# Will this change to a Trainium2 kernel pass its check?

The kernel runs 3 model parts in a row (t5enc, olmod, granited) on the 8 cores of one Trainium2 chip. It is written with Tile and Bass and kept as a source tree under src/, which a build step joins into one file. The check builds it, runs it in the instruction-level simulator with the race detector on, and compares the outputs with a reference. The source before the change passes.

## The change

~~~diff
--- a/src/granited/plan.py
+++ b/src/granited/plan.py
@@ -2,9 +2,9 @@
 from src.common.spans import A, B, C, D, E, F, G, H, I, J, K, L, M, N, O, Q, S
 from src.granited.config import BATCH, KT_PITCH
 PLACES = {
-    "kc": places(8192, K.at, I.at),
-    "wq": places(8192, K.at + 8192, D.at),
-    "wo": places(8192, K.at + 16384, B.at + 8192),
+    "kc": places(8192, D.at, I.at),
+    "wq": places(8192, K.at + 16384, K.at),
+    "wo": places(8192, K.at + 8192, B.at + 8192),
     "wk": place(G.at, 2048),
     "wv": place(G.at + 2048, 2048),
     "vc": place(G.at + 4096, 8192),
@@ -13,6 +13,7 @@
     "gains": place(H.end - 192, 192),
     "gain_g_a": place(H.end - 1216, 1024),
     "own_half": place(H.end - 1280, 64),
+    "angles_wide": place(H.end - 1792, 512),
     "wgu": places(16384, L.at, F.at, A.at, A.at + 16384),
     "wd": places(8192, F.at + 16384, M.at, C.at, C.at + 8192),
 }
@@ -23,7 +24,6 @@
     {
         "kt": 2 * BATCH * KT_PITCH, "rot_q0": 256, "rot_q1": 256, "rot_k": 256, "mask": 64, "ones_d": 256, "eps": 32, "angles": 128,
         "keep": 256, "swap": 256, "cos_sin": 32, "rot_full": 256, "rep_m": 256, "xt_in": 1024, "x_own": 512,
-        "angles_wide": 512,
     },
 )
 PLACES |= pack(
--- a/src/olmod/config.py
+++ b/src/olmod/config.py
@@ -19,7 +19,7 @@
 NT = 4
 NR = NG // NT
 NEG = -(2.0**100)
-WARM_A, WARM_B, WARM_Z, WARM_X = 6, 16, 6, 3
+WARM_A, WARM_B, WARM_Z, WARM_X = 2, 4, 6, 3
 def input_shard_spec():
     cols, own, cache = (None, EVERY), (EVERY,), (None, EVERY, None, None)
     return {
--- a/src/olmod/inputs.py
+++ b/src/olmod/inputs.py
@@ -2,13 +2,13 @@
 from src.common.types import BF16, D, F32, P
 from src.olmod.config import B, DC, FL, HD, HL, NG, NJ, NL
 PIECE = 4 * KIB
-EARLY = 8
 def load_list(k):
-    k.kc, k.vc, k.wg, k.wu = [], [], [], []
+    k.kc, k.vc, k.wg, k.wu = [], [], [None] * DC, [None] * DC
     k.wd, k.wd_tiles = [[None] * 4 for _ in range(2)], [[], []]
     units = [("w", lambda: _projections(k))]
-    units += [(which, lambda which=which, g=g: _cache(k, which, g)) for which in "kv" for g in range(NG)]
-    units.insert(1 + NG + EARLY, ("out", lambda: _out(k)))
+    units += [("k", lambda g=g: _cache(k, "k", g)) for g in range(NG)]
+    units += [("out", lambda: _out(k))]
+    units += [("v", lambda g=g: _cache(k, "v", g)) for g in range(NG)]
     units += [("mlp", lambda n=n: _mlp(k, n)) for n in range(4)]
     units += [("down", lambda: _down(k)), ("down", lambda: _last_down(k))]
     return LoadList(k.stream, k.name, units, PIECE)
@@ -37,7 +37,7 @@
     loads = []
     for place, chunks in (("gate", k.wg), ("up", k.wu)):
         t = k.sb(place, [P, 4, FL], BF16, slot=n)
-        chunks += [t[:, c, :] for c in range(4)]
+        chunks[4 * n : 4 * n + 4] = [t[:, c, :] for c in range(4)]
         loads.append(Load(t, by_partition(k.ins[f"w_{place}"], DC)[:, 4 * n : 4 * n + 4, :]))
     return loads
 def _down_rows(k):
--- a/src/olmod/plan.py
+++ b/src/olmod/plan.py
@@ -1,29 +1,33 @@
 from src.common.arena import pack, place, places
-from src.common.spans import A, B, C, D, E, F, G, H, I, J, K, L, M, N, O, Q, S
+from src.common.spans import A, B, C, D, E, F, H, I, J, K, L, M, N, O, Q, S
 from src.olmod.config import NG
 PAGE = 4096
 def _pages(span):
     return [span.at + PAGE * g for g in range(span.size // PAGE)]
-_KEYS = _pages(L) + _pages(D) + _pages(F)
-_VALUES = _pages(G)[:1] + _pages(B) + _pages(G)[1:] + _pages(K)[:4]
-assert len(_KEYS) == len(_VALUES) == NG
+_KEYS = _pages(L) + _pages(K) + _pages(D)
+assert len(_KEYS) == NG
 PLACES = {
-    "wqkv": place(K.at, 8192, 3),
+    "wqkv": places(8192, I.at, N.at, M.at),
     "k": places(PAGE, *_KEYS),
-    "v": places(PAGE, *_VALUES),
-    "kt": place(A.at, PAGE, 6),
+    "v": places(PAGE, *_KEYS),
+    "kt": place(F.at, PAGE, 6),
     "wo": place(I.at, 8192),
     "z_mine": place(I.at + PAGE, PAGE),
-    "gate": places(8192, _KEYS[0], _KEYS[4], _KEYS[8], K.at + 16384),
-    "up": places(8192, _KEYS[2], _KEYS[6], _KEYS[10], M.at),
+    "gate": places(8192, F.at, F.at + 16384, L.at, K.at),
+    "up": places(8192, F.at + 8192, M.at, L.at + 8192, K.at + 8192),
     "down": place(A.at, 8192, 3),
-    "down_f": place(_VALUES[1], PAGE),
-    "down_q": place(_VALUES[2], 2048, 2),
-    "x1n": place(_VALUES[3], PAGE),
-    "res": place(_VALUES[4], 2048),
-    "sg": place(_VALUES[5], PAGE),
+    "down_f": place(B.at, PAGE),
+    "down_q": place(B.at + PAGE, 2048, 2),
+    "x1n": place(B.at + 2 * PAGE, PAGE),
+    "res": place(B.at + 3 * PAGE, 2048),
+    "sg": place(B.at + 4 * PAGE, PAGE),
     "xn": place(J.at, PAGE),
     "gains": place(S.end - 1024, 1024),
+    "e": place(N.at, 4352),
+    "et": place(N.at + 4352, 3264),
+    "x1t": place(N.at, 1536),
+    "mt_all": place(N.at + 1536, 1536),
+    "junk": place(N.at + 3072, 256, 2),
 }
 PLACES |= pack(
     [C.whole], {"ss_all": 384, "a_all": 4096, "b_all": 4160, "z_all": 4096, "d_all": 2080, "a_mine": 512, "b_mine": 544, "ss_m": 32}
@@ -36,12 +40,11 @@
     },
 )
 PLACES |= pack(
-    [O.whole, N.whole, E.whole, (S.at, S.end - 1024)],
+    [(O.at, O.at + 3072), (S.at, S.end - 1024), (E.at + 3072, E.end)],
     {
         "xt": 1536, "sq": 384, "ss_mine": 384, "qkg": 768, "vn": 512, "ss_row": 32, "ss_junk": 384, "scales": 32, "mx": 32, "m": 32,
-        "nb": 32, "sums": 32, "den": 32, "diag_den": 384, "rden": 384, "mixt": 192, "e": 4352, "et": 3264, "mt_all": 1536,
-        "x1t": 1536, "d_mine": 544, "ss_a": 32, "r_a": 32, "diag": 96, "ss_parts": 32, "hid": (1024, 2), "hidt": (384, 2),
-        "junk": (256, 2),
+        "nb": 32, "sums": 32, "den": 32, "diag_den": 384, "rden": 384, "mixt": 192, "d_mine": 544, "ss_a": 32, "r_a": 32, "diag": 96,
+        "ss_parts": 32, "hid": (1024, 2), "hidt": (384, 2),
     },
 )
 BANKS = {
--- a/src/olmod/stages.py
+++ b/src/olmod/stages.py
@@ -32,40 +32,46 @@
 def project(k):
     transpose_x(k)
     project_qk(k)
+    k.loads.take()
     k.exchange.stack_row(k.ss_all, k.ss_mine)
-def attend(k):
+def attend(k, idle):
     build_rotation(k)
     rotate_qk(k)
     kt = {}
     for g in range(NG):
         kt[g] = keys_transpose(k, g)
+        k.loads.take()
         if g == 2:
             open_scores(k)
         if g == NT - 1:
             project_v(k)
-        if g % NT == NT - 1:
-            k.loads.take()
         if g % NT == 0 and g:
             scores(k, g // NT - 1, kt)
     row_scales(k)
     scores(k, NR - 1, kt)
     k.loads.take(2)
     softmax(k)
+    idle()
     transpose_weights(k)
     for g in range(NG):
         weighted_values(k, g)
         if g == 3:
             denominators(k)
-    k.loads.take()
+        if g in (NT - 1, 2 * NT - 1):
+            k.loads.take()
     mix_to_rows(k)
     k.exchange.gather_rows(k.a_all, k.a_mine, B)
-def feed_forward(k):
+def feed_forward(k, idle, behind_loads):
     ex = k.exchange
     build_gains(k)
+    idle()
     warm_pe(k, WARM_A, k.zeros, ring="tp")
     output_projection(k)
     ex.gather_rows(k.b_all, k.b_mine, B)
     residual_on_pe(k)
+    idle()
+    k.loads.take(2)
+    behind_loads()
     warm_pe(k, WARM_B, k.zeros, ring="tp")
     warm_pe(k, WARM_X, k.zeros, k.b_all[:].bitcast(BF16)[:, 0, :8], ring="tp")
     first_residual(k)
--- a/src/schedule.py
+++ b/src/schedule.py
@@ -26,14 +26,12 @@
     t5enc.start(enc)
     t5enc.open_attention(enc)
     t5enc.attend(enc)
-    t5enc.feed_forward(enc)
-    encoder_to_olmo(enc, olmo)
+    t5enc.feed_forward(enc, lambda: olmo.loads.take(behind=enc.last_mm))
+    idle = encoder_to_olmo(enc, olmo)
     olmod.project(olmo)
-    olmo.loads.until("mlp")
-    olmod.attend(olmo)
+    olmod.attend(olmo, idle)
     granited.prepare(gran)
-    gran.loads.take(START)
-    olmod.feed_forward(olmo)
+    olmod.feed_forward(olmo, idle, lambda: gran.loads.take(START))
     olmo_to_granite(olmo, gran)
     gran.loads.beside = t5enc_output.store_outputs(enc, enc.nc.sync)
     granited.run(gran, olmo.res)
@@ -42,21 +40,23 @@
 def encoder_to_olmo(enc, olmo):
     olmod.alloc_landing(olmo)
     t5enc_output.open_outputs(enc, olmo.landing)
-    for n in range(len(DOWN_PARTS)):
+    olmo.loads.until("out")
+    parts = iter(range(len(DOWN_PARTS)))
+    def part():
+        n = next(parts)
         t5enc_output.down_part(enc, n)
         if n == 0:
             columns_to_rows(enc.exchange, olmo.xn, enc.yown[0])
-            olmo.loads.take(7, behind=enc.down_done[n])
         t5enc_output.send_output(enc, n)
-        if n == 1:
-            olmod_inputs.load_rows(olmo)
-            olmod_consts.build_constants(olmo)
-        if n == 2:
-            olmo.loads.take(7)
-            olmod_consts.build_attention_constants(olmo)
+    part()
+    part()
+    olmod_inputs.load_rows(olmo)
+    olmod_consts.build_constants(olmo)
+    part()
+    olmod_consts.build_attention_constants(olmo)
     enc.nc.scalar.preload_act_table_set("natural_log_exp_and_others")
     olmod.alloc_sends(olmo)
-    olmo.loads.take(8)
+    return part
 def olmo_to_granite(olmo, gran):
     packed = olmod.finish(olmo, lambda: granited.while_scattered(gran), lambda: granited.while_gathered(gran))
     gran.loads.take(GATHERED, behind=packed)
--- a/src/t5enc/plan.py
+++ b/src/t5enc/plan.py
@@ -57,6 +57,6 @@
     "ss": (6, 4),
     "tot": (7,),
     "ffn": (0, 1, 2, 3),
-    "down": tuple(range(7)),
+    "down": (4, 5, 6, 5, 3, 3),
 }
 
--- a/src/t5enc/stages.py
+++ b/src/t5enc/stages.py
@@ -98,7 +98,7 @@
     ffn_matmuls(k, 0, 1, "u", second[1], (0,))
     rstd_chain(k, 0)
     k.exchange.close()
-def feed_forward(k):
+def feed_forward(k, beside):
     k.hidall = [[k.sb("hidall", [P, CORES, HALF], BF16, slot=FT * half + j) for j in range(FT)] for half in range(2)]
     k.x1all[1] = k.sb("x1all", [P, 2, CORES, HALF], BF16, slot=1)
     k.exchange.open([*k.hidall[0][:2], k.x1all[1], k.ssall[1]], sends=5)
@@ -126,6 +126,7 @@
     ffn_matmuls(k, 1, 0, "g", last[0])
     rstd_chain(k, 1)
     ffn_matmuls(k, 1, 0, "u", last[1])
+    beside()
     rstd_spread(k, 1)
     ffn_hidden(k, 1, 0, *last)
     for j in range(1, FT):
~~~

## Review

Nothing has been printed yet apart from the change itself, which moves tiles in three plans, reorders loads and defers parts of the encoder output. What order do the stages take in src/schedule.py, and which calls bound the loads before the change?

~~~text
$ cat -n src/schedule.py | sed -n '1,80p'
1	from src.common.consts import build_shared
2	from src.common.handover import columns_to_rows
3	from src.common.program import Layer, Program
4	from src.granited import inputs as granited_inputs
5	from src.granited import plan as granited_plan
6	from src.granited import stages as granited
7	from src.granited.config import GATHERED, START
8	from src.olmod import consts as olmod_consts
9	from src.olmod import inputs as olmod_inputs
10	from src.olmod import output as olmod_output
11	from src.olmod import plan as olmod_plan
12	from src.olmod import stages as olmod
13	from src.t5enc import inputs as t5enc_inputs
14	from src.t5enc import output as t5enc_output
15	from src.t5enc import plan as t5enc_plan
16	from src.t5enc import stages as t5enc
17	from src.t5enc.config import DOWN_PARTS
18	def run(tc, stack, ins, outs):
19	    program = Program(tc, stack)
20	    enc = Layer(program, "t5enc", t5enc_plan.PLACES, t5enc_plan.BANKS, ins, outs[0])
21	    olmo = Layer(program, "olmod", olmod_plan.PLACES, olmod_plan.BANKS, ins, outs[1])
22	    gran = Layer(program, "granited", granited_plan.PLACES, granited_plan.BANKS, ins, outs[2])
23	    enc.loads, olmo.loads, gran.loads = t5enc_inputs.load_list(enc), olmod_inputs.load_list(olmo), granited_inputs.load_list(gran)
24	    stack.enter_context(tc.manual_schedule())
25	    build_shared(program)
26	    t5enc.start(enc)
27	    t5enc.open_attention(enc)
28	    t5enc.attend(enc)
29	    t5enc.feed_forward(enc)
30	    encoder_to_olmo(enc, olmo)
31	    olmod.project(olmo)
32	    olmo.loads.until("mlp")
33	    olmod.attend(olmo)
34	    granited.prepare(gran)
35	    gran.loads.take(START)
36	    olmod.feed_forward(olmo)
37	    olmo_to_granite(olmo, gran)
38	    gran.loads.beside = t5enc_output.store_outputs(enc, enc.nc.sync)
39	    granited.run(gran, olmo.res)
40	    for layer in (enc, olmo, gran):
41	        layer.loads.close()
42	def encoder_to_olmo(enc, olmo):
43	    olmod.alloc_landing(olmo)
44	    t5enc_output.open_outputs(enc, olmo.landing)
45	    for n in range(len(DOWN_PARTS)):
46	        t5enc_output.down_part(enc, n)
47	        if n == 0:
48	            columns_to_rows(enc.exchange, olmo.xn, enc.yown[0])
49	            olmo.loads.take(7, behind=enc.down_done[n])
50	        t5enc_output.send_output(enc, n)
51	        if n == 1:
52	            olmod_inputs.load_rows(olmo)
53	            olmod_consts.build_constants(olmo)
54	        if n == 2:
55	            olmo.loads.take(7)
56	            olmod_consts.build_attention_constants(olmo)
57	    enc.nc.scalar.preload_act_table_set("natural_log_exp_and_others")
58	    olmod.alloc_sends(olmo)
59	    olmo.loads.take(8)
60	def olmo_to_granite(olmo, gran):
61	    packed = olmod.finish(olmo, lambda: granited.while_scattered(gran), lambda: granited.while_gathered(gran))
62	    gran.loads.take(GATHERED, behind=packed)
63	    granited.open_layers(gran)
64	    olmod_output.store(olmo, olmo.nc.scalar)
~~~

The order is printed: lines 26 to 39 run encoder, olmod and granited stages under manual_schedule, and lines 32, 49, 55 and 59 bound olmod's loads. The plan files use span letters A to S whose byte ranges have not been printed. What byte range does each span in src/common/spans.py cover, so that overlaps can be computed?

~~~text
$ cat -n src/common/spans.py | sed -n '1,60p'
1	from dataclasses import dataclass
2	@dataclass(frozen=True)
3	class Span:
4	    at: int
5	    size: int
6	    @property
7	    def end(self):
8	        return self.at + self.size
9	    @property
10	    def whole(self):
11	        return self.at, self.end
12	_NEXT = [0]
13	def _span(size):
14	    at = _NEXT[0]
15	    _NEXT[0] += size
16	    return Span(at, size)
17	A = _span(24576)
18	B = _span(20480)
19	C = _span(16384)
20	D = _span(8192)
21	E = _span(4096)
22	F = _span(24576)
23	G = _span(12288)
24	H = _span(3072)
25	I = _span(8192)
26	J = _span(6144)
27	K = _span(24576)
28	L = _span(16384)
29	M = _span(12288)
30	N = _span(8192)
31	O = _span(6144)
32	Q = _span(10752)
33	S = _span(5984)
34	SHARED = _span(512)
35	SBUF_BYTES = 212832
36	assert _NEXT[0] == SBUF_BYTES, _NEXT
~~~

The change edits src/olmod/plan.py. Which unchanged tiles lie in the spans the change reuses?

~~~text
$ cat -n src/olmod/plan.py | sed -n '1,75p'
1	from src.common.arena import pack, place, places
2	from src.common.spans import A, B, C, D, E, F, G, H, I, J, K, L, M, N, O, Q, S
3	from src.olmod.config import NG
4	PAGE = 4096
5	def _pages(span):
6	    return [span.at + PAGE * g for g in range(span.size // PAGE)]
7	_KEYS = _pages(L) + _pages(D) + _pages(F)
8	_VALUES = _pages(G)[:1] + _pages(B) + _pages(G)[1:] + _pages(K)[:4]
9	assert len(_KEYS) == len(_VALUES) == NG
10	PLACES = {
11	    "wqkv": place(K.at, 8192, 3),
12	    "k": places(PAGE, *_KEYS),
13	    "v": places(PAGE, *_VALUES),
14	    "kt": place(A.at, PAGE, 6),
15	    "wo": place(I.at, 8192),
16	    "z_mine": place(I.at + PAGE, PAGE),
17	    "gate": places(8192, _KEYS[0], _KEYS[4], _KEYS[8], K.at + 16384),
18	    "up": places(8192, _KEYS[2], _KEYS[6], _KEYS[10], M.at),
19	    "down": place(A.at, 8192, 3),
20	    "down_f": place(_VALUES[1], PAGE),
21	    "down_q": place(_VALUES[2], 2048, 2),
22	    "x1n": place(_VALUES[3], PAGE),
23	    "res": place(_VALUES[4], 2048),
24	    "sg": place(_VALUES[5], PAGE),
25	    "xn": place(J.at, PAGE),
26	    "gains": place(S.end - 1024, 1024),
27	}
28	PLACES |= pack(
29	    [C.whole], {"ss_all": 384, "a_all": 4096, "b_all": 4160, "z_all": 4096, "d_all": 2080, "a_mine": 512, "b_mine": 544, "ss_m": 32}
30	)
31	PLACES |= pack(
32	    [(J.at + PAGE, J.end), Q.whole, H.whole],
33	    {
34	        "zeros": 1024, "ident_f": 512, "ones_f": 512, "row_b": 1536, "row_g": 1024, "kt_new": 3072, "v_new": 3072,
35	        "mask_b": 1280, "qm": 768, "rot": 512, "perm_f": 384, "perm": 192, "mask_a": 64, "eps": 32, "cols": 32,
36	    },
37	)
38	PLACES |= pack(
39	    [O.whole, N.whole, E.whole, (S.at, S.end - 1024)],
40	    {
41	        "xt": 1536, "sq": 384, "ss_mine": 384, "qkg": 768, "vn": 512, "ss_row": 32, "ss_junk": 384, "scales": 32, "mx": 32, "m": 32,
42	        "nb": 32, "sums": 32, "den": 32, "diag_den": 384, "rden": 384, "mixt": 192, "e": 4352, "et": 3264, "mt_all": 1536,
43	        "x1t": 1536, "d_mine": 544, "ss_a": 32, "r_a": 32, "diag": 96, "ss_parts": 32, "hid": (1024, 2), "hidt": (384, 2),
44	        "junk": (256, 2),
45	    },
46	)
47	BANKS = {
48	    "tp": (7, 5, 6),
49	    "b": (0, 1, 2, 3, 4),
50	}
~~~

The three idle points of the change lie inside the olmod stages, which have not been printed. In what order do these stages allocate tiles around the idle points?

~~~text
$ cat -n src/olmod/stages.py | sed -n '1,80p'
1	from src.common.exchange import halves
2	from src.common.matmul import warm_pe
3	from src.common.types import BF16, CORES, F32, P
4	from src.olmod.attention import (
5	    denominators, keys_transpose, mix_to_rows, open_scores, scores, softmax, transpose_weights, weighted_values,
6	)
7	from src.olmod.config import B, DC, FH, HC, NG, NL, NR, NT, WARM_A, WARM_B, WARM_X, WARM_Z
8	from src.olmod.consts import build_gains, build_rotation
9	from src.olmod.mlp import down, finish_down, gate_up, silu_product, sum_partials, transpose_hidden
10	from src.olmod.oproj import first_residual, first_residual_rows, output_projection, residual_on_pe
11	from src.olmod.output import second_residual
12	from src.olmod.qkv import project_qk, project_v, rotate_qk, row_scales, transpose_x
13	from src.olmod.rows import ROW, ROWS2
14	def alloc_landing(k):
15	    k.xn = k.sb("xn", [B, CORES, NL], BF16)
16	    k.x = k.xn[:].rearrange("b r n -> b (r n)")
17	    k.ss_all = k.sb("ss_all", [CORES, 2 * B], F32)
18	    k.a_all = k.sb("a_all", [B, CORES, NL], BF16)
19	    k.b_all = k.sb("b_all", [B, CORES, ROW], F32)
20	    k.z_all = k.sb("z_all", [B, CORES, NL], BF16)
21	    k.d_all = k.sb("d_all", [ROWS2, 4, ROW], F32)
22	    k.nc.gpsimd.memset(k.d_all[:], 0.0)
23	    k.ss_m = k.sb("ss_m", [ROWS2, 1], F32)
24	    k.nc.gpsimd.memset(k.ss_m[:], 1.0)
25	    k.landing = [k.xn, k.ss_all, k.a_all, k.b_all, k.z_all, k.d_all]
26	    k.v_dram = k.nc.dram_tensor("v_new_rows", [B, NL], BF16)
27	def alloc_sends(k):
28	    k.a_mine, k.b_mine = k.sb("a_mine", [B, NL], BF16), k.sb("b_mine", [B, ROW], F32)
29	    k.hid = [k.sb("hid", [B, HC], BF16) for _ in range(2)]
30	    k.hidt = [k.sb("hidt", [P, FH, B], BF16) for _ in range(2)]
31	    k.junk = [k.sb("junk", [B, P], BF16) for _ in range(2)]
32	def project(k):
33	    transpose_x(k)
34	    project_qk(k)
35	    k.exchange.stack_row(k.ss_all, k.ss_mine)
36	def attend(k):
37	    build_rotation(k)
38	    rotate_qk(k)
39	    kt = {}
40	    for g in range(NG):
41	        kt[g] = keys_transpose(k, g)
42	        if g == 2:
43	            open_scores(k)
44	        if g == NT - 1:
45	            project_v(k)
46	        if g % NT == NT - 1:
47	            k.loads.take()
48	        if g % NT == 0 and g:
49	            scores(k, g // NT - 1, kt)
50	    row_scales(k)
51	    scores(k, NR - 1, kt)
52	    k.loads.take(2)
53	    softmax(k)
54	    transpose_weights(k)
55	    for g in range(NG):
56	        weighted_values(k, g)
57	        if g == 3:
58	            denominators(k)
59	    k.loads.take()
60	    mix_to_rows(k)
61	    k.exchange.gather_rows(k.a_all, k.a_mine, B)
62	def feed_forward(k):
63	    ex = k.exchange
64	    build_gains(k)
65	    warm_pe(k, WARM_A, k.zeros, ring="tp")
66	    output_projection(k)
67	    ex.gather_rows(k.b_all, k.b_mine, B)
68	    residual_on_pe(k)
69	    warm_pe(k, WARM_B, k.zeros, ring="tp")
70	    warm_pe(k, WARM_X, k.zeros, k.b_all[:].bitcast(BF16)[:, 0, :8], ring="tp")
71	    first_residual(k)
72	    k.nc.scalar.preload_act_table_set("silu_and_others")
73	    gate_up(k, 0, range(DC))
74	    silu_product(k, 0)
75	    gate_up(k, 1, range(DC // 2))
76	    transpose_hidden(k, 0)
77	    gate_up(k, 1, range(DC // 2, DC))
78	    silu_product(k, 1)
79	    k.nc.scalar.preload_act_table_set("natural_log_exp_and_others")
80	    down(k, range(3))
~~~

olmod plan puts junk at N.at+3072, inside wqkv slot 1 at N.at and e at N.at, and stages.py line 31 allocates junk in alloc_sends, before project. Open hazard: junk over wqkv. Which docs describe overlapping tiles and releases?

~~~text
$ grep -rnE 'overlap|release|offset=' docs
(library or docs, not printed)
~~~

The search pointed to docs/trainium-docs/programming-models/02-tile.md line 48. Does order follow allocation or first write?

~~~text
$ cat -n docs/trainium-docs/programming-models/02-tile.md | sed -n '26,84p'
(library or docs, not printed)
~~~

02-tile.md line 48 puts the wait of a tile placed with offset= at its first write: by then each tile that was written before on those bytes must be past its last use. It names no wait at the allocation. wo at I.at now shares bytes with wqkv slot 0, and its load is issued after project_qk. Which wqkv slots do project_qk and project_v read in src/olmod/qkv.py?

~~~text
$ cat -n src/olmod/qkv.py | sed -n '1,80p'
1	from src.common.matmul import accumulate
2	from src.common.norms import sum_partitions
3	from src.common.transpose import columns, transposes
4	from src.common.types import ACT, ALU, BF16, CORES, F32, P
5	from src.olmod.config import B, DC, GP, HD, HL, NG, NL, NR, NT, SCALE, SG
6	from src.olmod.rows import inverse_rms
7	def transpose_x(k):
8	    k.xt = k.sb("xt", [P, DC, B], BF16)
9	    ps = k.ps("tp", [P, DC, B], BF16)
10	    transposes(k.nc, ps, columns(k.x, DC), k.const["ident"])
11	    k.nc.vector.tensor_copy(k.xt[:], ps[:])
12	def project_qk(k):
13	    nc = k.nc
14	    wq, wk = k.wqkv[:2]
15	    k.ps_qk = k.ps("b", [P, 2 * HL, B], F32)
16	    for t, w in enumerate((wq, wk)):
17	        for h in range(HL):
18	            accumulate(nc, k.ps_qk[:, HL * t + h, :], [(w[:, c, h * HD : (h + 1) * HD], k.xt[:, c, :]) for c in range(DC)])
19	    sq = k.sb("sq", [P, 2 * HL, B], BF16)
20	    nc.scalar.activation(sq[:], k.ps_qk[:], ACT.Square)
21	    ps_ss = k.ps("b", [1, 2, B], F32)
22	    sum_partitions(nc, ps_ss[:], [sq[:, h::HL, :] for h in range(HL)], k.const["ones"][:, 0:1])
23	    k.ss_mine = k.sb("ss_mine", [1, 2 * B], F32)
24	    nc.vector.tensor_copy(k.ss_mine[:], ps_ss[:].rearrange("o t b -> o (t b)"))
25	def rotate_qk(k):
26	    nc = k.nc
27	    qkg = k.sb("qkg", [P, 2 * HL, B], F32)
28	    nc.vector.tensor_tensor(qkg[:], k.ps_qk[:], k.gqk.unsqueeze(2).to_broadcast([P, 2 * HL, B]), ALU.mult)
29	    ps = k.ps("b", [P, 2 * HL, B], F32)
30	    accumulate(nc, ps[:], [(k.rot[:], qkg[:])])
31	    heads = lambda h: ps[:, h : h + HL, :].rearrange("p h b -> p b h")
32	    n = B // NR
33	    for s in range(NR):
34	        q = heads(0)[:, n * s : n * (s + 1), :].rearrange("p (t l) h -> p t l h", t=NT)
35	        nc.vector.tensor_copy(k.qm[:, s, :, GP * s : GP * (s + 1)].rearrange("p t (l h) -> p t l h", h=HL), q)
36	    new = k.kt_new[:].rearrange("p g i s -> p (g i) s")[:, :, 0].rearrange("p (b h) -> p b h", h=HL)
37	    nc.vector.tensor_copy(new, heads(HL))
38	def project_v(k):
39	    nc = k.nc
40	    wv = k.wqkv[2]
41	    ps_v = k.ps("tp", [B, NL], F32)
42	    accumulate(nc, ps_v[:], [(k.xt[:, c, :], wv[:, c, :]) for c in range(DC)])
43	    vn = k.sb("vn", [B, NL], BF16)
44	    nc.scalar.copy(vn[:], ps_v[:])
45	    nc.gpsimd.dma_start(out=k.v_dram[:, :], in_=vn[:])
46	    src = k.v_dram.rearrange("b n -> (b n)").rearrange("(g i e) -> i g e", g=NG, i=GP)
47	    nc.gpsimd.dma_start(out=k.v_new[0:P:SG, :, :], in_=src)
48	def row_scales(k):
49	    nc = k.nc
50	    ps_t = k.ps("tp", [P, 2, B], F32)
51	    sum_partitions(nc, ps_t[:].rearrange("p t b -> p (t b)"), [k.ss_all[:]], k.ones_f[:CORES, :])
52	    ss, junk = k.sb("ss_row", [P, 2], F32), k.sb("ss_junk", [P, B, HL], F32)
53	    rows = k.perm_f[:].rearrange("p s t i -> p (s t i)").rearrange("p (b h) -> p b h", h=HL)
54	    for i in range(2):
55	        spread = ps_t[:, i, :].unsqueeze(2).to_broadcast([P, B, HL])
56	        kw = dict(scale=1.0, scalar=0.0, op0=ALU.mult, op1=ALU.add, accum_out=ss[:, i : i + 1])
57	        nc.vector.tensor_tensor_reduce(out=junk[:], in0=spread, in1=rows, **kw)
58	    inverse_rms(k, ss[:], ss[:])
59	    k.r_new, k.scales = ss[:, 1:2], k.sb("scales", [P, 2], F32)
60	    nc.vector.tensor_scalar(k.scales[:, 0:1], ss[:, 0:1], SCALE, None, ALU.mult)
61	    nc.vector.tensor_tensor(k.scales[:, 1:2], k.scales[:, 0:1], k.r_new, ALU.mult)
~~~

wo overlays wqkv slot 0, project_v reads slot 2. granited tiles move to D.at, K.at and H.end-1792 and its START loads move behind the last deferred part. Which places do the remaining granited tiles take?

~~~text
$ cat -n src/granited/plan.py | sed -n '1,60p'
1	from src.common.arena import pack, place, places
2	from src.common.spans import A, B, C, D, E, F, G, H, I, J, K, L, M, N, O, Q, S
3	from src.granited.config import BATCH, KT_PITCH
4	PLACES = {
5	    "kc": places(8192, K.at, I.at),
6	    "wq": places(8192, K.at + 8192, D.at),
7	    "wo": places(8192, K.at + 16384, B.at + 8192),
8	    "wk": place(G.at, 2048),
9	    "wv": place(G.at + 2048, 2048),
10	    "vc": place(G.at + 4096, 8192),
11	    "wkv": place(M.at + 8192, 4096),
12	    "gain_rows": place(M.at + 8192, 4096),
13	    "gains": place(H.end - 192, 192),
14	    "gain_g_a": place(H.end - 1216, 1024),
15	    "own_half": place(H.end - 1280, 64),
16	    "wgu": places(16384, L.at, F.at, A.at, A.at + 16384),
17	    "wd": places(8192, F.at + 16384, M.at, C.at, C.at + 8192),
18	}
19	assert A.end == B.at
20	PLACES |= pack([(N.at, O.end)], {"mg": (1024, 2), "xm": (1024, 2), "hg": (2048, 2), "xa": (1024, 2), "out": 4096})
21	PLACES |= pack(
22	    [Q.whole, (B.at + 16384, B.end)],
23	    {
24	        "kt": 2 * BATCH * KT_PITCH, "rot_q0": 256, "rot_q1": 256, "rot_k": 256, "mask": 64, "ones_d": 256, "eps": 32, "angles": 128,
25	        "keep": 256, "swap": 256, "cos_sin": 32, "rot_full": 256, "rep_m": 256, "xt_in": 1024, "x_own": 512,
26	        "angles_wide": 512,
27	    },
28	)
29	PLACES |= pack(
30	    [J.whole, S.whole, E.whole, (H.at, H.end - 1280)],
31	    {
32	        "ptx": 4352, "gain_g_m": 1024, "xr": (256, 2), "qx": 2112, "xg": 1024, "qkv": 192, "vrep": 256, "p": 512, "vxp": 256,
33	        "mixn": 128, "hz": 512, "th": 512, "zu": 512, "hid": 256, "last": 128, "mix_send": (256, 2), "x_send": (128, 2),
34	        "h_send": (256, 2), "fin": 512, "diag": (128, 2), "dsum": (32, 2), "hi": (64, 2), "lo": (64, 2), "root": (128, 2),
35	        "rstd": (128, 2), "bias": (32, 2), "sums": (32, 2), "pn": (32, 2), "tot": (32, 2), "rinv": (32, 2), "pr": (32, 2), "hr": (32, 2),
36	    },
37	)
38	BANKS = {
39	    "s": (0,),
40	    "kt": (2, 3),
41	    "first": (5, 6),
42	    "mm": (4, 5, 6),
43	    "small": (7,),
44	}
~~~

Still open: granited qx at S.at+0..2112 and xg at 2112..3136 against olmod d_mine, moved to S. Where does granited allocate and first write S tiles?

~~~text
$ grep -rnE '"(qx|xg|vrep|p|vxp|mixn|hz|th|zu|hid|last|root|rstd|diag|hi|lo|angles_wide|xt_in|x_own|own_half|gain_g_a|gain_g_m|xr|ptx|kt)"|memset|filled\(|^def (prepare|while_|open_layers|run)' src/granited
src/granited/stages.py:12:def prepare(k):
src/granited/stages.py:20:    k.own_half = k.sb("own_half", [64 + BATCH, BATCH], BF16)
src/granited/stages.py:22:def while_scattered(k):
src/granited/stages.py:25:    zero_backgrounds(k, ("qx", [BATCH * 32 + 32]))
src/granited/stages.py:26:def while_gathered(k):
src/granited/stages.py:27:    zero_backgrounds(k, ("ptx", [4, 16 * 32 + 32]))
src/granited/stages.py:29:def open_layers(k):
src/granited/stages.py:36:def run(k, halves):
src/granited/norm.py:8:    xg = k.sb("xg", [P, KCH, BATCH], BF16)
src/granited/norm.py:11:    full = k.sb("diag", [P, BATCH], F32)
src/granited/norm.py:19:    hi, lo = k.sb("hi", [P, cols], BF16), k.sb("lo", [P, cols], BF16)
src/granited/norm.py:27:    root, r = (k.sb(name, [P, ms.shape[1]], F32) for name in ("root", "rstd"))
src/granited/mlp.py:23:    hz, th, zu = (k.sb(name, [P, P], F32) for name in ("hz", "th", "zu"))
src/granited/mlp.py:28:    hid = k.sb("hid", [P, P], BF16)
src/granited/consts.py:11:    k.ones_d = filled(k, "ones_d", [P, P], BF16, 1.0 / D)
src/granited/consts.py:12:    k.eps = filled(k, "eps", [P, 1], F32, EPS)
src/granited/consts.py:15:    k.kt = k.sb("kt", [P, BATCH, KT_PITCH], BF16)
src/granited/consts.py:27:    swap = k.swap = filled(k, "swap", [P, 2, 2, 32], BF16, 0.0)
src/granited/consts.py:33:    wide = k.sb("angles_wide", [1, 2, 4, 32], BF16)
src/granited/plan.py:14:    "gain_g_a": place(H.end - 1216, 1024),
src/granited/plan.py:15:    "own_half": place(H.end - 1280, 64),
src/granited/plan.py:24:        "kt": 2 * BATCH * KT_PITCH, "rot_q0": 256, "rot_q1": 256, "rot_k": 256, "mask": 64, "ones_d": 256, "eps": 32, "angles": 128,
src/granited/plan.py:25:        "keep": 256, "swap": 256, "cos_sin": 32, "rot_full": 256, "rep_m": 256, "xt_in": 1024, "x_own": 512,
src/granited/plan.py:26:        "angles_wide": 512,
src/granited/plan.py:32:        "ptx": 4352, "gain_g_m": 1024, "xr": (256, 2), "qx": 2112, "xg": 1024, "qkv": 192, "vrep": 256, "p": 512, "vxp": 256,
src/granited/plan.py:33:        "mixn": 128, "hz": 512, "th": 512, "zu": 512, "hid": 256, "last": 128, "mix_send": (256, 2), "x_send": (128, 2),
src/granited/plan.py:34:        "h_send": (256, 2), "fin": 512, "diag": (128, 2), "dsum": (32, 2), "hi": (64, 2), "lo": (64, 2), "root": (128, 2),
src/granited/plan.py:35:        "rstd": (128, 2), "bias": (32, 2), "sums": (32, 2), "pn": (32, 2), "tot": (32, 2), "rinv": (32, 2), "pr": (32, 2), "hr": (32, 2),
src/granited/plan.py:40:    "kt": (2, 3),
src/granited/attention.py:44:    vrep = k.sb("vrep", [P, BATCH, GRP], BF16)
src/granited/attention.py:54:    p = k.sb("p", [P, 2, P], BF16)
src/granited/attention.py:76:    vxp = k.sb("vxp", [P, E], F32)
src/granited/attention.py:85:    mixn = k.sb("mixn", [P, E], BF16)
src/granited/residual.py:10:    xt = k.sb("xt_in", [P, KCH, BATCH], BF16)
src/granited/residual.py:14:    own = k.sb("x_own", [64 + BATCH, OWN], BF16)
src/granited/residual.py:22:    xr = k.sb("xr", [P, 2, BATCH], F32)
src/granited/residual.py:32:    new = k.sb("xr", [P, 2, BATCH], F32)
src/granited/residual.py:37:    last = k.sb("last", [P, 2, BATCH], BF16)
src/granited/keys.py:6:def key_blocks(k, kc, blocks, ring="kt"):
~~~

In the tail of src/olmod/stages.py, in which order do z_mine, d_mine, the exchanges and the two granited callbacks run?

~~~text
$ cat -n src/olmod/stages.py | sed -n '78,125p'
78	    silu_product(k, 1)
79	    k.nc.scalar.preload_act_table_set("natural_log_exp_and_others")
80	    down(k, range(3))
81	    transpose_hidden(k, 1)
82	    down(k, range(3, FH))
83	    k.z_mine = k.sb("z_mine", [B, CORES * NL], BF16)
84	    finish_down(k)
85	def finish(k, while_scattered, while_gathered):
86	    ex, n = k.exchange, B // 2
87	    part = lambda peer, half: halves(k.z_mine, n)(half)[:, NL * peer : NL * (peer + 1)]
88	    ex.pairs(k.z_all, part, lambda rank, half: halves(k.z_all, n)(half)[:, rank, :], rows=n)
89	    first_residual_rows(k)
90	    ex.settle(k.ss_mine, k.a_mine, k.b_mine, k.z_mine)
91	    while_scattered()
92	    warm_pe(k, WARM_Z, k.zeros, ring="tp")
93	    k.d_mine = k.sb("d_mine", [B, ROW], F32)
94	    packed = sum_partials(k)
95	    place = lambda rank, half: halves(k.d_all, n, 64 * (rank // 4))(half)[:, rank % 4, :]
96	    ex.gather_pairs(k.d_all, halves(k.d_mine, n), place, rows=n)
97	    ex.close()
98	    while_gathered()
99	    second_residual(k)
100	    return packed
~~~

stages.py line 91 runs while_scattered before d_mine is made at 93; granited/stages.py line 25 zeroes qx there. Packed sizes put d_mine at S.at+2080, qx at S.at+0 to 2112. Where is zero_backgrounds defined, and which lines read or write qx later?

~~~text
$ grep -rnE 'qx|zero_backgrounds|backgrounds|memset|d_mine' src
src/olmod/stages.py:22:    k.nc.gpsimd.memset(k.d_all[:], 0.0)
src/olmod/stages.py:24:    k.nc.gpsimd.memset(k.ss_m[:], 1.0)
src/olmod/stages.py:93:    k.d_mine = k.sb("d_mine", [B, ROW], F32)
src/olmod/stages.py:96:    ex.gather_pairs(k.d_all, halves(k.d_mine, n), place, rows=n)
src/olmod/mlp.py:52:        pipe.done("sum_packed", k.d_mine, k.gains, *k.junk, *tiles)
src/olmod/mlp.py:61:            square, scale = pack_half(k, n, ps, k.gains[:, 1, :], k.d_mine)
src/olmod/plan.py:43:        "x1t": 1536, "d_mine": 544, "ss_a": 32, "r_a": 32, "diag": 96, "ss_parts": 32, "hid": (1024, 2), "hidt": (384, 2),
src/olmod/oproj.py:40:    k.nc.gpsimd.memset(k.x1n[32:64], 0.0)
src/common/consts.py:7:    (engine or k.nc.vector).memset(t[:], value)
src/common/consts.py:12:    nc.vector.memset(ones[:], 1.0)
src/common/exchange.py:75:            self.tc.nc.gpsimd.memset(t[0:1, 0:1], 0.0)
src/granited/stages.py:5:from src.granited.consts import build_constants, build_patterns, build_rotations, gain_tile, transpose_gains, zero_backgrounds
src/granited/stages.py:16:    zero_backgrounds(k, ("rot_q0", [P]), ("rot_q1", [P]), ("rot_k", [P]))
src/granited/stages.py:25:    zero_backgrounds(k, ("qx", [BATCH * 32 + 32]))
src/granited/stages.py:27:    zero_backgrounds(k, ("ptx", [4, 16 * 32 + 32]))
src/granited/consts.py:16:def zero_backgrounds(k, *shapes):
src/granited/plan.py:32:        "ptx": 4352, "gain_g_m": 1024, "xr": (256, 2), "qx": 2112, "xg": 1024, "qkv": 192, "vrep": 256, "p": 512, "vxp": 256,
src/granited/attention.py:31:    blocks = k.qx[:, 0 : 32 * BATCH].rearrange("p (b f) -> p b f", f=32)[:, :, 0:GRP]
src/granited/attention.py:39:        return k.qx[rows, 32 * b - 4 * i : 32 * b - 4 * i + 32], k.kt[rows, b, 0:129]
~~~

mlp.py line 61 writes d_mine through pack_half; attention.py lines 31 and 39 take slices of the same qx. Doc line 48 makes d_mine's first write wait for qx's last use. Does zero_backgrounds at line 16 write all of qx at once, and in which dtype?

~~~text
$ cat -n src/granited/consts.py | sed -n '1,50p'
1	from src.common.consts import filled, rotation, rows_to_columns
2	from src.common.transpose import columns, transposes
3	from src.common.types import BF16, D, F32, P
4	from src.granited.config import BATCH, E, EPS, KCH, KT_PITCH, LAYERS
5	def build_constants(k):
6	    nc, ident = k.nc, k.const["ident"]
7	    k.mask = k.sb("mask", [P, BATCH], BF16)
8	    for q in range(4):
9	        rows = slice(32 * q, 32 * q + 32)
10	        nc.vector.tensor_copy(k.mask[rows, :], ident[rows, rows])
11	    k.ones_d = filled(k, "ones_d", [P, P], BF16, 1.0 / D)
12	    k.eps = filled(k, "eps", [P, 1], F32, EPS)
13	    k.rep_m = k.sb("rep_m", [P, 4, BATCH], BF16)
14	    nc.vector.tensor_copy(k.rep_m[:], k.mask[:].unsqueeze(1).to_broadcast([P, 4, BATCH]))
15	    k.kt = k.sb("kt", [P, BATCH, KT_PITCH], BF16)
16	def zero_backgrounds(k, *shapes):
17	    for name, shape in shapes:
18	        t = k.sb(name, [P, *shape], BF16)
19	        setattr(k, name, t)
20	        k.nc.scalar.memzero(t[:])
21	def build_patterns(k):
22	    v, ident = k.nc.vector, k.const["ident"]
23	    keep = k.keep = k.sb("keep", [P, 2, E], BF16)
24	    for head in range(2):
25	        rows = slice(64 * head, 64 * head + 64)
26	        v.tensor_copy(keep[rows], ident[rows, rows].unsqueeze(1).to_broadcast([64, 2, E]))
27	    swap = k.swap = filled(k, "swap", [P, 2, 2, 32], BF16, 0.0)
28	    for q in range(4):
29	        rows = slice(32 * q, 32 * q + 32)
30	        v.tensor_copy(swap[rows, :, 1 - q % 2, :], ident[rows, rows].unsqueeze(1).to_broadcast([32, 2, 32]))
31	def build_rotations(k):
32	    v = k.nc.vector
33	    wide = k.sb("angles_wide", [1, 2, 4, 32], BF16)
34	    v.tensor_copy(wide[:], k.angles[:].unsqueeze(2).to_broadcast([1, 2, 4, 32]))
35	    turn = k.ps("small", [P, 2], F32)
36	    rows_to_columns(k.nc, turn, [wide[:, i].rearrange("o q n -> o (q n)") for i in range(2)], k.const["ones"][0:1, 0:1])
37	    cs = k.sb("cos_sin", [P, 2], F32)
38	    v.tensor_scalar_mul(cs[:], turn[:], 0.125)
39	    for q in (1, 3):
40	        rows = slice(32 * q, 32 * q + 32)
41	        v.tensor_scalar_mul(cs[rows, 1:2], cs[rows, 1:2], -1.0)
42	    full = k.sb("rot_full", [P, P], BF16)
43	    swap = k.swap[:].rearrange("p a b c -> p (a b c)")
44	    rotation(k.nc, full[:], k.keep[:].rearrange("p a b -> p (a b)"), [(slice(0, P), swap)], cs[:, 0:1], cs[:, 1:2])
45	    v.tensor_copy(k.rot_q0[0:64], full[0:64])
46	    k.nc.scalar.copy(k.rot_q1[64:128], full[64:128])
47	    v.tensor_scalar_mul(k.rot_k[0:64], full[0:64], 8.0)
48	def transpose_gains(k):
49	    ps = k.ps("mm", [P, KCH, 2 * LAYERS], BF16)
50	    transposes(k.nc, ps, columns(k.gain_rows, KCH), k.const["ident"])
~~~

consts.py lines 18 to 20 make qx BF16, [P, 1056], and zero it whole: 2112 bytes, as planned. granited's load order, its prepare and the middle of its run stay open. Does the check refuse the changed kernel over d_mine and qx?

## Verdict

1. The change moves olmod tiles, defers encoder parts 3 to 5, reorders loads and moves granited places.
2. wo over wqkv slot 0: closed, project_qk reads slots 0 and 1 before the take, project_v slot 2. junk over wqkv and e: closed, the wait comes at the first write, and line 48 of 02-tile.md names none at the allocation.
3. angles_wide ends at own_half's start and begins above olmod's 1216 packed H bytes: closed.
4. d_mine: removing e, et, mt_all and x1t from the pack and cutting O to 3072 bytes fills O with xt, sq, ss_mine, qkg (1536+384+384+768). In S, vn to mixt take 512+32+384+6*32+384+384+192 = 2080, so d_mine starts at S.at+2080. Before, it lay in O.
5. granited packs ptx, gain_g_m and xr in J, then qx at S.at, 1056*2 = 2112 bytes. They share 32 bytes.
6. olmod/stages.py line 91 zeroes qx (granited/stages.py 25) before sum_partials writes d_mine (mlp.py 61). granited attention uses qx afterwards (attention.py 31, 39), likely behind olmod.res, which likely needs d_mine. d_mine's first write waits for qx's last use: a cycle.
7. Open: granited load order and prepare's banks; weighed lower. If Tile tracked only touched bytes, the cycle might not form; line 48 speaks of tiles.

Forecast: deadlock.

## The check

~~~text
tile_stack_t5enc_olmod_granited.py: 49 modules, 2294 lines
E   concourse.bass_interp.DeadlockException: Deadlock detected!
E   Tile olmod_d_mine_578_5159 (needed by I-9008, InstRemoteWaitInc from src/common/pipeline.py:10) is waiting for a slot of tag 'olmod_d_mine_578' (without tag= or offset=, a tile's tag is its name) of pool 'arena' (bufs=1); live tiles on the bytes of that tag's free slots: granited_qx_576_5150.
E   If tiles on the same bytes must be live at the same time, give one of them other bytes, for example with offset= or a larger ring window.
Core 0 deadlocked waiting for tile slot olmod_d_mine_578_5159 (space=SB, bytes=69632, tag=Some("olmod_d_mine_578_arena_95")) in I-9008
(cores stuck: [0]; every core's waits and its program are in check.log)
1 failed
~~~

## Finding the cause

The check answered yes: olmod d_mine waits for its bytes behind live granited_qx. Moving d_mine clear of qx needs the other granited writes near it. What else do prepare, while_scattered, while_gathered and open_layers write?

~~~text
$ cat -n src/granited/stages.py | sed -n '1,60p'
1	from src.common.handover import select_half
2	from src.common.types import ACT, BF16, CORES, D, P
3	from src.granited.attention import new_values, project, rotate, scores, softmax, transpose_weights, weighted_values
4	from src.granited.config import BATCH, KCH, LAYERS
5	from src.granited.consts import build_constants, build_patterns, build_rotations, gain_tile, transpose_gains, zero_backgrounds
6	from src.granited.inputs import load_small
7	from src.granited.keys import ALL_BLOCKS, join_kv, key_blocks
8	from src.granited.mlp import down, gather_hidden, hidden
9	from src.granited.norm import scaled_input
10	from src.granited.oproj import gather_mix, project_out
11	from src.granited.residual import add_and_gather, finish, own_slice, transpose_input, transpose_own
12	def prepare(k):
13	    load_small(k)
14	    build_constants(k)
15	    build_patterns(k)
16	    zero_backgrounds(k, ("rot_q0", [P]), ("rot_q1", [P]), ("rot_k", [P]))
17	    build_rotations(k)
18	    transpose_gains(k)
19	    k.first_gain = gain_tile(k, "g_a", 0)
20	    k.own_half = k.sb("own_half", [64 + BATCH, BATCH], BF16)
21	    select_half(k.nc, k.own_half[:], k.const["ident"], k.program.index())
22	def while_scattered(k):
23	    k.first_wkv = join_kv(k, k.w["wk", 0], k.w["wv", 0])
24	    key_blocks(k, k.w["kc", 0], ALL_BLOCKS[1::2], "first")
25	    zero_backgrounds(k, ("qx", [BATCH * 32 + 32]))
26	def while_gathered(k):
27	    zero_backgrounds(k, ("ptx", [4, 16 * 32 + 32]))
28	    key_blocks(k, k.w["kc", 0], ALL_BLOCKS[::2], "first")
29	def open_layers(k):
30	    k.landing = {}
31	    for name, shape in (("mg", [CORES, 2 * BATCH]), ("xm", [KCH, BATCH]), ("hg", [2, KCH * BATCH]), ("xa", [KCH, BATCH])):
32	        for l in range(2):
33	            k.landing[name, l] = k.sb(name, [P, *shape], BF16)
34	    k.landing["out", 0] = k.sb("out", [BATCH, D], BF16)
35	    k.exchange.open(list(k.landing.values()), sends=4 * LAYERS)
36	def run(k, halves):
37	    w = k.w
38	    k.nc.scalar.preload_act_table(ACT.Sqrt)
39	    xt, xr = transpose_input(k, halves), None
40	    own = own_slice(k, halves)
41	    for l in range(LAYERS):
42	        gain = gain_tile(k, "g_a", l) if l else k.first_gain
43	        wkv = join_kv(k, w["wk", l], w["wv", l]) if l else k.first_wkv
44	        mg, xm, hg = (k.landing[name, l % 2] for name in ("mg", "xm", "hg"))
45	        xg, parts = scaled_input(k, xt, gain, BATCH)
46	        qkv, r = project(k, xg, parts, w["wq", l], wkv)
47	        rotate(k, qkv, r)
48	        s = scores(k)
49	        vx = new_values(k, qkv, r)
50	        p, pn, sums = softmax(k, s)
51	        transpose_weights(k, p)
52	        gather_mix(k, weighted_values(k, w["vc", l], pn, sums, vx), mg)
53	        if l == 0:
54	            xr = transpose_own(k, own)
55	        gain = gain_tile(k, "g_m", l)
56	        ps, last = project_out(k, mg, w["wo", l])
57	        k.loads.batch(last)
58	        xr = add_and_gather(k, ps, xr, xm)
59	        gather_hidden(k, hidden(k, xm, gain, [w["wgu", l, half] for half in range(2)]), hg)
60	        if l + 1 < LAYERS:
~~~

In src/olmod/mlp.py, which tiles packed in S does sum_partials use after qx is zeroed, besides d_mine?

~~~text
$ cat -n src/olmod/mlp.py | sed -n '1,75p'
1	from src.common.activation import gated
2	from src.common.matmul import side_by_side
3	from src.common.pipeline import Pipeline
4	from src.common.transpose import columns, copier, transposes
5	from src.common.types import ACT, BF16, CORES, F32, P
6	from src.olmod.config import B, DC, FH, HC
7	from src.olmod.rows import column_halves, pack_half
8	def gate_up(k, half, chunks):
9	    if half == chunks[0] == 0:
10	        k.ps_gu = [k.ps("b", [P, HC], F32) for _ in range(2)]
11	    cols = slice(HC * half, HC * (half + 1))
12	    accs = [k.ps_gu[half][row : row + B, :] for row in (0, 64)]
13	    steps = [[(k.x1t[:, c, :], w[c][:, cols]) for w in (k.wg, k.wu)] for c in chunks]
14	    side_by_side(k.nc, accs, steps, start=chunks[0] == 0, stop=chunks[-1] == DC - 1)
15	def silu_product(k, half):
16	    ps = k.ps_gu[half]
17	    gated(k.nc, k.hid[half][:], ps[:B, :], ps[64 : 64 + B, :], ACT.Silu, [k.sg[:, half, :]])
18	def transpose_hidden(k, half):
19	    tp = k.ps("tp", [P, FH, B], BF16)
20	    transposes(k.nc, tp, columns(k.hid[half], FH), k.const["ident"])
21	    copier(k.nc, 1 - half)[1](k.hidt[half][:], tp[:])
22	def down_block(k, half, f, q):
23	    accs = [k.ps_z[n][q][64 * n : 64 * n + B, :] for n in range(2)]
24	    step = [(k.hidt[half][:, f, :], k.wd[half][f][n][q]) for n in range(2)]
25	    return side_by_side(k.nc, accs, [step], start=half == f == 0, stop=half == 1 and f == FH - 1)
26	def down(k, blocks):
27	    if blocks[0] == 0:
28	        k.ps_z = [[k.ps("b", [P, 512], F32) for q in range(2)] for n in range(2)]
29	    for f in blocks:
30	        for q in range(2):
31	            down_block(k, 0, f, q)
32	def finish_down(k):
33	    with Pipeline(k, "finish_down") as pipe:
34	        pipe.done("summed", k.hidt[1], *k.wd_tiles[1])
35	        pipe.done("packed", k.z_mine, *k.ps_z[0], *k.ps_z[1])
36	        for f in range(FH):
37	            for q in range(2):
38	                last = down_block(k, 1, f, q)
39	                if f == FH - 1:
40	                    pipe.signal(last, "summed")
41	        for n in range(2):
42	            engine, copy = copier(k.nc, n)
43	            for q in range(2):
44	                pipe.wait(engine, "summed", q + 1)
45	                at = 1024 * n + 512 * q
46	                pipe.signal(copy(k.z_mine[:, at : at + 512], k.ps_z[n][q][64 * n : 64 * n + B, :]), "packed")
47	def sum_partials(k):
48	    nc = k.nc
49	    tiles, ps = column_halves(k)
50	    with Pipeline(k, "sum_partials") as pipe:
51	        pipe.done("added", k.z_all, k.const["ident"])
52	        pipe.done("sum_packed", k.d_mine, k.gains, *k.junk, *tiles)
53	        parts = [[(k.const["ident"][:B, :B], k.z_all[:, r, P * n : P * (n + 1)]) for n in range(2)] for r in range(CORES)]
54	        pipe.signal(side_by_side(nc, ps, parts), "added")
55	        pipe.wait(nc.scalar, "added")
56	        pipe.wait(nc.vector, "added")
57	        for n in range(2):
58	            if n:
59	                pipe.wait(nc.scalar, "scaled")
60	                pipe.wait(nc.vector, "squared")
61	            square, scale = pack_half(k, n, ps, k.gains[:, 1, :], k.d_mine)
62	            pipe.signal(square, "sum_packed" if n else "squared")
63	            pipe.signal(scale, "sum_packed" if n else "scaled")
64	    return pipe.section
~~~

In src/olmod/output.py, which packed tiles does second_residual use after while_gathered?

~~~text
$ cat -n src/olmod/output.py | sed -n '1,40p'
1	from src.common.types import ALU, F32
2	from src.olmod.config import B
3	from src.olmod.rows import ROWS2, inverse_rms, sum_squares, values
4	def second_residual(k):
5	    nc = k.nc
6	    parts = k.sb("ss_parts", [B, 2], F32)
7	    for n in range(2):
8	        sum_squares(k, parts[:, n : n + 1], k.d_all[64 * n : 64 * n + B])
9	    for n in range(2):
10	        nc.vector.tensor_tensor(k.ss_m[64 * n : 64 * n + B], parts[:, 0:1], parts[:, 1:2], ALU.add)
11	    inverse_rms(k, k.ss_m[:], k.ss_m[:])
12	    nc.vector.scalar_tensor_tensor(k.res[:ROWS2], values(k.d_all), k.ss_m[:], k.x1n[:ROWS2], ALU.mult, ALU.add)
13	def store(k, queue):
14	    for n in range(2):
15	        rows = k.res[64 * n : 64 * n + B].rearrange("b r n -> b (r n)")
16	        queue.dma_start(out=k.out[:, 1024 * n : 1024 * (n + 1)], in_=rows)
~~~

The pack itself now decides the new offset. In which order do the lines of the changed olmod plan name the tiles packed into O, S and E?

~~~text
$ cat -n src/olmod/plan.py | sed -n '30,54p'
30	    "junk": place(N.at + 3072, 256, 2),
31	}
32	PLACES |= pack(
33	    [C.whole], {"ss_all": 384, "a_all": 4096, "b_all": 4160, "z_all": 4096, "d_all": 2080, "a_mine": 512, "b_mine": 544, "ss_m": 32}
34	)
35	PLACES |= pack(
36	    [(J.at + PAGE, J.end), Q.whole, H.whole],
37	    {
38	        "zeros": 1024, "ident_f": 512, "ones_f": 512, "row_b": 1536, "row_g": 1024, "kt_new": 3072, "v_new": 3072,
39	        "mask_b": 1280, "qm": 768, "rot": 512, "perm_f": 384, "perm": 192, "mask_a": 64, "eps": 32, "cols": 32,
40	    },
41	)
42	PLACES |= pack(
43	    [(O.at, O.at + 3072), (S.at, S.end - 1024), (E.at + 3072, E.end)],
44	    {
45	        "xt": 1536, "sq": 384, "ss_mine": 384, "qkg": 768, "vn": 512, "ss_row": 32, "ss_junk": 384, "scales": 32, "mx": 32, "m": 32,
46	        "nb": 32, "sums": 32, "den": 32, "diag_den": 384, "rden": 384, "mixt": 192, "d_mine": 544, "ss_a": 32, "r_a": 32, "diag": 96,
47	        "ss_parts": 32, "hid": (1024, 2), "hidt": (384, 2),
48	    },
49	)
50	BANKS = {
51	    "tp": (7, 5, 6),
52	    "b": (0, 1, 2, 3, 4),
53	}
~~~

In which order do the granited load units come?

~~~text
$ cat -n src/granited/inputs.py | sed -n '1,45p'
1	from src.common.stream import Load, LoadList, by_chunk, by_partition
2	from src.common.types import BF16, OWN, P
3	from src.granited.config import BATCHES, E, HID, KCH, LAYERS
4	def load_list(k):
5	    k.w, units = {}, []
6	    for l in range(LAYERS):
7	        names = [(_wq, l), (_wkv, l)] if l else [(_kc, 0), (_wkv, 0), (_wq, 0)]
8	        names += [(_vc, l), (_wo, l), *((_wgu, l, half, which) for half in range(2) for which in range(2))]
9	        names += [(_kc, l + 1)] if l + 1 < LAYERS else []
10	        units += names + [(_wd, l, a) for a in range(2)]
11	    units = [(f"layer {args[0]}", lambda unit=unit, args=args: unit(k, *args)) for unit, *args in units]
12	    return LoadList(k.stream, k.name, units, batches=BATCHES)
13	def _tile(k, key, place, shape, slot=0):
14	    if key not in k.w:
15	        k.w[key] = k.sb(place, [P, *shape], BF16, slot=slot)
16	    return k.w[key]
17	def _rows(k, name, l):
18	    return by_partition(k.ins[name][l], KCH)
19	def _wq(k, l):
20	    return [Load(_tile(k, ("wq", l), "wq", [KCH, 256], l), _rows(k, "w_q", l))]
21	def _wkv(k, l):
22	    return [Load(_tile(k, (name, l), name, [KCH, E]), _rows(k, "w_" + name[1], l)) for name in ("wk", "wv")]
23	def _kc(k, l):
24	    return [Load(_tile(k, ("kc", l), "kc", [64 * E], l), k.ins["k_past"][l].rearrange("b o (q s) e -> (b o q) (s e)", q=4))]
25	def _vc(k, l):
26	    src = k.ins["v_past"][l].rearrange("(b1 b2) o (p c) e -> (b2 o p) b1 (c e)", b2=2, c=4)
27	    return [Load(_tile(k, ("vc", l), "vc", [16, 4 * E]), src)]
28	def _wo(k, l):
29	    return [Load(_tile(k, ("wo", l), "wo", [KCH, OWN], l), by_chunk(k.ins["w_o"][l]))]
30	def _wgu(k, l, half, which):
31	    t = _tile(k, ("wgu", l, half), "wgu", [2, KCH // 2, HID], 2 * (l % 2) + half)
32	    rows = slice(half * KCH // 2, (half + 1) * KCH // 2)
33	    return [Load(t, _rows(k, ("w_gate", "w_up")[which], l)[:, rows, :], part=t[:, which])]
34	def _wd(k, l, a):
35	    t = _tile(k, ("wd", l, a), "wd", [KCH, OWN], 2 * (l % 2) + a)
36	    return [Load(t, k.ins["w_down"][l].rearrange("(a p c) n -> a p c n", a=2, c=KCH)[a])]
37	def load_small(k):
38	    k.gain_rows = k.sb("gain_rows", [2 * LAYERS, KCH * P], BF16)
39	    k.angles = k.sb("angles", [1, 2, 32], BF16)
40	    loads = [Load(k.angles, k.ins[name][:, :], part=k.angles[:, i, :]) for i, name in enumerate(("cos", "sin"))]
41	    for i, name in enumerate(("g_a", "g_m")):
42	        loads.append(Load(k.gain_rows, k.ins[name][:, :], part=k.gain_rows[LAYERS * i : LAYERS * (i + 1), :]))
43	    k.stream.small("granited_rows", loads, k.nc.scalar)
~~~

granited/inputs.py lines 7 to 10 put kc, wkv, wq and vc of layer 0 first, then wo and wgu; none lies in S. plan.py lines 43 to 47 confirm the offsets. Does packing d_mine behind ss_parts, above qx, cure the cycle?

The scheduler at the build names olmod d_mine waiting for bytes held by live granited_qx. With e, et, mt_all and x1t out of the pack and O cut to 3072 bytes, src/olmod/plan.py lines 43 to 46 place d_mine at S.at+2080: vn to mixt take 512+32+384+6*32+384+384+192. granited packs qx at S.at with 2112 bytes, so 32 bytes are shared. finish calls while_scattered at olmod/stages.py line 91, where granited/stages.py line 25 zeroes qx; sum_partials writes d_mine afterwards (mlp.py line 61). qx is used again in granited attention, behind olmod.res, which comes from d_all, gathered from d_mine. d_mine waits for qx's last use and qx's last use waits for d_mine. The change to the pack set it off; d_mine lay in O before.

~~~diff
--- a/src/olmod/plan.py
+++ b/src/olmod/plan.py
@@ -43,8 +43,8 @@
     [(O.at, O.at + 3072), (S.at, S.end - 1024), (E.at + 3072, E.end)],
     {
         "xt": 1536, "sq": 384, "ss_mine": 384, "qkg": 768, "vn": 512, "ss_row": 32, "ss_junk": 384, "scales": 32, "mx": 32, "m": 32,
-        "nb": 32, "sums": 32, "den": 32, "diag_den": 384, "rden": 384, "mixt": 192, "d_mine": 544, "ss_a": 32, "r_a": 32, "diag": 96,
-        "ss_parts": 32, "hid": (1024, 2), "hidt": (384, 2),
+        "nb": 32, "sums": 32, "den": 32, "diag_den": 384, "rden": 384, "mixt": 192, "ss_a": 32, "r_a": 32, "diag": 96,
+        "ss_parts": 32, "d_mine": 544, "hid": (1024, 2), "hidt": (384, 2),
     },
 )
 BANKS = {
~~~

The build likely gets past d_mine, which then starts at S.at+2272, that is 2080+32+32+96+32, above qx's end at 2112. The tile ss_a falls under qx but is last read in first_residual, before qx is zeroed. The check likely passes.

~~~text
tile_stack_t5enc_olmod_granited.py: 49 modules, 2294 lines
Relative error of output 0 in the simulator: 3.908e-03
Relative error of output 1 in the simulator: 6.238e-03
Relative error of output 2 in the simulator: 7.130e-03
1 passed
~~~

## Why

In src/olmod/plan.py the change cut the pack's O span to 3072 bytes and dropped N, so d_mine moved from O to S.at+2080. granited's qx fills S.at to S.at+2112: 32 bytes are shared. finish in src/olmod/stages.py zeroes qx through while_scattered before sum_partials writes d_mine. granited's attention uses qx again, behind olmod's res, computed from d_all, gathered from d_mine. By 02-tile.md, the first write to a tile placed with offset= is held until each tile written before it on those bytes is past its last use: a cycle. The build stopped with d_mine waiting and granited_qx live on its bytes; the next run's one edit packed d_mine at S.at+2272, and it passed.

With qx zeroed before d_mine is written and used again afterwards, the build deadlocked where the two shared bytes and went through where they shared none.

Read before the verdict: src/schedule.py:1-80, src/common/spans.py:1-60, src/olmod/plan.py:1-75, src/olmod/stages.py:1-80, docs/trainium-docs/programming-models/02-tile.md:26-84, src/olmod/qkv.py:1-80, src/granited/plan.py:1-60, src/olmod/stages.py:78-125, src/granited/consts.py:1-50.
